# Will this change to a Trainium2 kernel pass its check?

The kernel runs 3 model parts in a row (opt350, modernb, gemma1b) on the 8 cores of one Trainium2 chip. It is written with Tile and Bass and kept as a source tree under src/, which a build step joins into one file. The check builds it, runs it in the instruction-level simulator with the race detector on, and compares the outputs with a reference. The source before the change passes.

## The change

~~~diff
--- a/src/common/exchange.py
+++ b/src/common/exchange.py
@@ -30,4 +30,8 @@
     def arrive(self, name):
         total, outs = self.sent.pop(name)
         self.cc.wait_inc(self.sems[name], total, acquire=outs)
+        if name in ("o_part0", "o_x11", "m_partf", "o_part1"):
+            with self.tc.tile_critical(name=f"probe_{name}"):
+                for k in range(2, 17, 2):
+                    self.tc.nc.sync.wait_ge(self.sems[name].sem, k)
 
~~~

## Review

The diff adds, for four names, a critical section of eight waits on the sync engine after the wait_inc in arrive. This read of src/common/exchange.py is to show how the semaphores are made, what total and outs are, and who increments the semaphores.

~~~text
$ cat -n src/common/exchange.py | sed -n '1,40p'
1	from concourse import mybir
2	from concourse.libnrt import CoreAddress, get_dma_mask_from_physical, logical_to_physical_core_id
3	from src.common.base import CORES, GROUPS
4	CORES_OF_NODE = 128
5	class Exchange:
6	    def __init__(self, ctx, names, outs):
7	        self.tc, self.names, self.sent = ctx.tc, names, {}
8	        self.outs = outs
9	    def open(self, stack):
10	        outs = [out for out in self.outs]
11	        self.cc = stack.enter_context(self.tc.collective(replica_groups=GROUPS, shared_outs=outs, sems=len(self.names)))
12	        self.sems = dict(zip(self.names, self.cc.sems))
13	    def send(self, name, out, in_, *, gather=None, scatter=None, sizes=None):
14	        inc = self.cc.remote_dma_broadcast_einops(out, in_, remote_sem=self.sems[name], repeat=gather, rearrange=scatter, sizes=sizes)
15	        total, outs = self.sent.get(name, (0, []))
16	        self.sent[name] = (total + inc, outs + [out])
17	    def collect(self, name, parts):
18	        sem, tc = self.sems[name], self.tc
19	        for arm in tc.SwitchCoreId([mybir.EngineType.Pool], n=CORES_OF_NODE):
20	            rank = arm.logical % CORES
21	            root = logical_to_physical_core_id(arm.logical - rank, arm.node_id_4)
22	            to = CoreAddress.from_physical(root)
23	            mask = get_dma_mask_from_physical(arm.pa.phys, root)
24	            for slot, in_ in parts:
25	                self.cc.remote_dma(slot(rank), in_, remote_sem=sem, pid=to.pnc, routing_id=to.rid, dma_engine_mask=mask)
26	            if rank == 0:
27	                senders = (logical_to_physical_core_id(arm.logical + r, arm.node_id_4) for r in range(CORES))
28	                total = sum(get_dma_mask_from_physical(sender, root).bit_count() for sender in senders)
29	                self.cc.wait_inc(sem, total * len(parts), acquire=[slot(r) for slot, _ in parts for r in range(CORES)])
30	    def arrive(self, name):
31	        total, outs = self.sent.pop(name)
32	        self.cc.wait_inc(self.sems[name], total, acquire=outs)
~~~

Lines 11-16 and 30-32 of exchange.py show that one semaphore per name is taken from the collective, that send adds the returned inc to a total, and that arrive waits for this total; they do not show the sizes of the increments. Which lines of src/ call arrive, send and collect, and with which names?

~~~text
$ grep -rnE '\.arrive\(|\.send\(|\.collect\(|Exchange\(|\.open\(|o_part|o_x1|m_part|tile_critical|wait_ge|nc\.sync' src
src/opt350/proj.py:8:    ctx.exchange.send(f"o_mix{b.i}", out, in_, scatter="R p (S t) -> S p R t", sizes=dict(S=8))
src/opt350/proj.py:9:    ctx.exchange.arrive(f"o_mix{b.i}")
src/opt350/proj.py:32:    t, x1T = A(f"o_x1Tg{i}"), A(f"o_x1T{i}")
src/opt350/proj.py:37:    ctx.exchange.send(f"o_x1{b.i}", ctx.arena(f"o_x1R{b.i}")[:], ctx.arena(f"o_x1T{b.i}")[:], gather="R p k t -> S p R k t")
src/opt350/proj.py:38:    ctx.exchange.arrive(f"o_x1{b.i}")
src/opt350/proj.py:43:    t, hat = A(f"o_x1g{i}"), A(f"o_hat{i}")
src/opt350/proj.py:45:    real.gpsimd.tensor_tensor(out=A(f"o_x1{i}")[:], in0=t[:], in1=A(f"o_b_a{i}")[:], op=ALU.add)
src/opt350/plan.py:37:        Buf(f"o_x1Tg{i}", (128, KC, b.own), BF16, f"o_proj{i}", f"o_proj{i}"),
src/opt350/plan.py:38:        Buf(f"o_x1T{i}", (128, KC, b.own), BF16, f"o_proj{i}", f"o_gather{i}"),
src/opt350/plan.py:39:        Buf(f"o_x1R{i}", (128, 8, KC, b.own), BF16, "o_qkv0", f"o_ffn{i}"),
src/opt350/plan.py:40:        Buf(f"o_x1g{i}", (128, w), BF16, f"o_gather{i}", f"o_gather{i}"),
src/opt350/plan.py:41:        Buf(f"o_x1{i}", (128, w), BF16, f"o_gather{i}", f"o_sum{i}"),
src/opt350/plan.py:43:        Buf(f"o_part{i}", (128, b.groups, D), BF16, f"o_ffn{i}", f"o_ffn{i}", over=f"o_x1R{i}"),
src/opt350/plan.py:44:        Buf(f"o_partR{i}", (128, b.groups, D), BF16, "o_qkv0", f"o_sum{i}"),
src/opt350/finish.py:8:    partR, x1, y = A(f"o_partR{i}"), A(f"o_x1{i}"), A(f"o_y{i}")
src/opt350/finish.py:26:    ctx.exchange.collect(f"y0{b.i}", [(slot, ctx.arena(f"o_y{b.i}")[:])])
src/opt350/finish.py:32:        ctx.nc.sync.dma_start(out=ctx.outs[0][b.cols, :], in_=ctx.y0[b.i][:, :])
src/opt350/ffn.py:12:    x1R, wup, hT = A(f"o_x1R{b.i}"), A("o_wup"), A(f"o_hT{b.i}")
src/opt350/ffn.py:22:    hT, w, part = A(f"o_hT{b.i}"), A("o_wdown"), A(f"o_part{b.i}")
src/opt350/ffn.py:34:    out, in_ = ctx.arena(f"o_partR{b.i}")[:], ctx.arena(f"o_part{b.i}")[:]
src/opt350/ffn.py:35:    ctx.exchange.send(f"o_part{b.i}", out, in_, scatter="R (S r) g c -> S (R r) g c", sizes=dict(S=8))
src/opt350/ffn.py:36:    ctx.exchange.arrive(f"o_part{b.i}")
src/opt350/load.py:15:        ctx.stream.load(f"o_x{i}", [(out[:, c], src[:, c]) for c in (slice(0, 512), slice(512, 1024))], (nc.sync, nc.scalar)[i])
src/opt350/load.py:18:        ctx.stream.load(f"o_w{name}", [(A(f"o_w{name}")[:], src)], (nc.scalar, nc.sync, nc.sync)[n])
src/gemma1b/finish.py:7:    ctx.exchange.collect("g_parts", [(lambda r: parts[:, r], ctx.arena("g_part")[:])])
src/gemma1b/ffn.py:11:    ctx.exchange.send("g_mix", mixR[:].rearrange("p r k b -> p r (k b)"), mixT[:].rearrange("p j c b -> p (j c b)"), gather="R p f -> S p R f")
src/gemma1b/ffn.py:12:    ctx.exchange.arrive("g_mix")
src/modernb/plan.py:11:    Buf("m_partf", (96, 256), BF16, "m_ffnf", "m_ffnf"),
src/modernb/plan.py:12:    Buf("m_partRf", (96, 8, 256), BF16, "o_qkv0", "m_sumf"),
src/modernb/plan.py:15:    Buf("m_part", (128, 3, D), BF16, "m_ffn", "m_ffn"),
src/modernb/plan.py:16:    Buf("m_partR", (128, 3, D), BF16, "switch", "m_sum"),
src/modernb/finish.py:8:    ctx.exchange.collect(f"y1{s.name}", [(slot(j), y[32 * j : 32 * j + own]) for j in range(ROWS.ranges)])
src/modernb/finish.py:13:            ctx.nc.sync.dma_start(out=ctx.outs[1][rows, :], in_=ctx.y1[rows, :])
src/modernb/ffn.py:52:    nc.vector.tensor_copy(out=A("m_partf")[:], in_=ps[:])
src/modernb/ffn.py:53:    ctx.exchange.send("m_partf", A("m_partRf")[:], A("m_partf")[:], gather="R p c -> S p R c")
src/modernb/ffn.py:54:    ctx.exchange.arrive("m_partf")
src/modernb/ffn.py:57:    nc, A, parts = ctx.nc, ctx.arena, ctx.arena("m_partRf")
src/modernb/ffn.py:67:        ctx.exchange.send("m_share", A(f"m_h2R{s.name}")[:], A(f"m_h2T{s.name}")[:], gather="R p k t -> S p R k t")
src/modernb/ffn.py:68:    ctx.exchange.arrive("m_share")
src/modernb/ffn.py:72:    nc, A, wd, part = ctx.nc, ctx.arena, ctx.arena("m_wdown"), ctx.arena("m_part")
(59 lines in all)
~~~

The same read left open how the collective's wait_inc is issued, on which engine, and whether the semaphore falls again afterwards. Where does lib/concourse define wait_inc, collective, tile_critical and remote_dma_broadcast_einops?

~~~text
$ grep -rnE 'def (wait_inc|collective|tile_critical|remote_dma_broadcast_einops|remote_dma_broadcast|wait_ge|wait_op)\b' lib/concourse
(library or docs, not printed)
~~~

The grep gave the senders: proj.py:37-38 for o_x1, opt350/ffn.py:35-36 for o_part, modernb/ffn.py:53-54 for m_partf. The library grep pointed to tile.py:727 for wait_inc, tile.py:952 for the broadcast and tile.py:2266 for collective. On which engine does wait_inc stand, and does it reset the semaphore?

~~~text
$ cat -n lib/concourse/tile.py | sed -n '715,790p'
(library or docs, not printed)
~~~

The same library grep pointed to tile_rust.pyi:849 for tile_critical. This read is to show which engines a critical section occupies, what it waits for and whether instructions inside it are ordered after an earlier wait on another engine.

~~~text
$ cat -n lib/concourse/tile_rust.pyi | sed -n '840,910p'
(library or docs, not printed)
~~~

The diff waits on sems[name].sem at thresholds 2 to 16, so the largest value decides whether the wait can end. The same grep pointed to tile.py:952 for the tile-level broadcast. What increment does it return?

~~~text
$ cat -n lib/concourse/tile.py | sed -n '950,1025p'
(library or docs, not printed)
~~~

tile.py:745-746 says the marker executes nothing by default, so the added eight waits are separate instructions; 1009 leaves the count to remote_sem_inc. The stub gave no semantics for critical sections. Open hazards: a partial count met by unordered increments, a total below 16, a section placed before its send. Where does the library report semaphore races and define the count?

~~~text
$ grep -rnE '[Ss]emaphore race|SemaphoreRace|semaphore_race|def remote_sem_inc|different increments|racing increments|partial (wait|count)|unordered increments|ambiguous' lib/concourse
(library or docs, not printed)
~~~

The stub at tile_rust.pyi:849-855 did not show on which engines a critical section blocks or how its instructions are ordered after the wait marker. Do the pages in docs/ state the rules for critical sections, semaphore races and the increments of a remote broadcast?

~~~text
$ grep -rnE 'tile_critical|critical section|race detector|semaphore race|remote_sem_inc|SemaphoreRace|happens.before' docs
(library or docs, not printed)
~~~

The docs grep pointed to programming-models/02-tile.md:118-140 for critical sections, to 324 for a wait on a kernel's own semaphore inside one and to 328 for a wait_inc inside one. What does the page say about entry without done=, the engines that take part, and a wait's position relative to the increment that it needs?

~~~text
$ cat -n docs/trainium-docs/programming-models/02-tile.md | sed -n '114,160p'
(library or docs, not printed)
~~~

The library grep placed SemaphoreRace in race_detector.pyi:42 and the increment in mybir.pyi:1175, but no rule was printed. Lines around 42 of the detector stub may say when a wait counts as racing with several increments; does this stub state it?

~~~text
$ cat -n lib/concourse/race_detector.pyi | sed -n '1,75p'
(library or docs, not printed)
~~~

The page says at 118-122 that, by default and without done=, the engines used in a section's body are held at its entry for, among other work, every wait_inc on a collective's sems that Tile has scheduled before it in the same context; the lines read of the detector stub state no rule for racing waits. The earlier grep pointed to 324 and 328 of this page. Can the section be scheduled ahead of the wait marker or send, and what orders it?

~~~text
$ cat -n docs/trainium-docs/programming-models/02-tile.md | sed -n '312,350p'
(library or docs, not printed)
~~~

Line 324 says of a kernel's own semaphore that Tile may place a wait inside a critical section ahead of the increment, which can hang; whether this reaches a collective's semaphore, and whether the marker is scheduled first here, is not settled by these lines. What do the pages say about a wait below the total while several senders increment one semaphore?

~~~text
$ grep -rnE '([Ss]emaphore|wait|count).{0,160}(in any order|different increments|which increment|whose increment|several (senders|peers|increments|engines|DMAs)|two (engines|DMAs|senders|increments)|intermediate|partial)|remote_sem.{0,120}(gains|increment)' docs
(nothing)
~~~

The last grep printed no line on waits below a total, so the detector's rule for partial counts stays unread, as do the increment size and the section's scheduled place. Of the hazards named, the partial waits weigh most, a hoisted section that stalls sync comes next. What does the check report for the changed kernel?

## Verdict

1. The change: exchange.py's arrive gains, for o_part0, o_x11, m_partf and o_part1, a critical section with sync waits for counts 2 to 16 on the name's semaphore.
2. Before: send (13-16) adds up the broadcast's increments, and arrive declares one wait for the whole total. tile.py:739-746 says that by default this marker itself executes nothing; this core's later accesses to the acquired buffers are held for the arrivals, among other instructions. A full total leaves no choice of increments.
3. Now: counts below the total can be met by whichever peers arrive first. The sends are at opt350/ffn.py:35, opt350/proj.py:37 and modernb/ffn.py:53; tile.py:1009 returns the increment, whose size was not read. It is likely 16, and a smaller total would hang.
4. Guard: 02-tile.md:118-120 holds the body's engines at the entry, by default and without done=, for every wait_inc on a collective's sems that Tile has scheduled before it in the same context. If the marker comes first, the added waits are likely harmless. Line 324 warns, for a kernel's own semaphore, that a wait in a section may be placed ahead of the increment, and the change adds no barrier between. This hazard is open and weighs most.
5. Deadlock: load.py:15 and 18 also give sync loads; a section placed ahead of a load that the send needs would hang. Open; it is likely that those loads are issued earlier.
6. Memory: the diff moves no tile, and the acquire list is unchanged.
7. The detector's rule was not found. Likely outcome: a section runs early and a partial wait is reported as met by unordered peers' increments.

Forecast: semaphore race.

## The check

~~~text
tile_stack_opt350_modernb_gemma1b.py: 39 modules, 2014 lines
E   concourse.bass_interp.WorkerRaceCondition: Worker process crashed during simulation: 1 (exit code 1), 2 (exit code 1), 3 (exit code 1), 4 (exit code 1), 5 (exit code 1), 6 (exit code 1), 7 (exit code 1), 8 (exit code 1)
E   Worker 1 raised bass_rust.SemaphoreRace: core 4 (I-976) increments semaphore 121:collective_2_88 from 2 to 4 and is ordered neither after SP (I-984)'s wait for it >= 2 nor after core 0 (I-976) (incremented it to 2), which that wait counted: on hardware it may land first and be what that wait saw instead.
E   (The other workers' errors are in this exception's `raised`, and on stderr.)
1 failed
~~~

## Finding the cause

The run answered with a semaphore race: core 4's I-976 is not ordered after SP's I-984 wait for at least 2, which core 0's I-976 had met. Which names, source lines and semaphores does check.log give for these instructions and for the other workers?

~~~text
$ grep -rnE 'SemaphoreRace|I-976|I-984|exchange\.py|ffn\.py|proj\.py|main\.py' check.log
31:bass_rust.SemaphoreRace: core 6 (I-976) increments semaphore 121:collective_2_88 from 2 to 4 and is ordered neither after SP (I-984)'s wait for it >= 2 nor after core 4 (I-976) (incremented it to 2), which that wait counted: on hardware it may land first and be what that wait saw instead.
47:bass_rust.SemaphoreRace: core 4 (I-976) increments semaphore 121:collective_2_88 from 2 to 4 and is ordered neither after SP (I-984)'s wait for it >= 2 nor after core 6 (I-976) (incremented it to 2), which that wait counted: on hardware it may land first and be what that wait saw instead.
63:bass_rust.SemaphoreRace: core 4 (I-976) increments semaphore 121:collective_2_88 from 2 to 4 and is ordered neither after SP (I-984)'s wait for it >= 2 nor after core 1 (I-976) (incremented it to 2), which that wait counted: on hardware it may land first and be what that wait saw instead.
79:bass_rust.SemaphoreRace: core 4 (I-976) increments semaphore 121:collective_2_88 from 2 to 4 and is ordered neither after SP (I-984)'s wait for it >= 2 nor after core 0 (I-976) (incremented it to 2), which that wait counted: on hardware it may land first and be what that wait saw instead.
95:bass_rust.SemaphoreRace: core 4 (I-976) increments semaphore 121:collective_2_88 from 2 to 4 and is ordered neither after SP (I-984)'s wait for it >= 2 nor after core 5 (I-976) (incremented it to 2), which that wait counted: on hardware it may land first and be what that wait saw instead.
111:bass_rust.SemaphoreRace: core 4 (I-976) increments semaphore 121:collective_2_88 from 2 to 4 and is ordered neither after SP (I-984)'s wait for it >= 2 nor after core 2 (I-976) (incremented it to 2), which that wait counted: on hardware it may land first and be what that wait saw instead.
127:bass_rust.SemaphoreRace: core 4 (I-976) increments semaphore 121:collective_2_88 from 2 to 4 and is ordered neither after SP (I-984)'s wait for it >= 2 nor after core 7 (I-976) (incremented it to 2), which that wait counted: on hardware it may land first and be what that wait saw instead.
143:bass_rust.SemaphoreRace: core 4 (I-976) increments semaphore 121:collective_2_88 from 2 to 4 and is ordered neither after SP (I-984)'s wait for it >= 2 nor after core 3 (I-976) (incremented it to 2), which that wait counted: on hardware it may land first and be what that wait saw instead.
158:E   Worker 1 raised bass_rust.SemaphoreRace: core 4 (I-976) increments semaphore 121:collective_2_88 from 2 to 4 and is ordered neither after SP (I-984)'s wait for it >= 2 nor after core 0 (I-976) (incremented it to 2), which that wait counted: on hardware it may land first and be what that wait saw instead.
~~~

Core 0 raised the semaphore to 2 and core 4 to 4, so one core adds 2 there; whether the total given to arrive equals the sum over 8 cores stays unread. Which lines of lib/concourse name remote_sem_inc, for which an earlier grep pointed to mybir.pyi:1175?

~~~text
$ grep -rnE 'remote_sem_inc|remote_sem_increment' lib/concourse
(library or docs, not printed)
~~~

The diff's section stands inside arrive, and the order of its callers around the sync loads is not printed yet. Which lines of src/ open the collective and switch branches?

~~~text
$ grep -rnE 'exchange\.open|exchange|tc\.(If|Switch|SwitchCoreId|collective|block|no_sync_barrier)|no_sync_barrier' src
src/opt350/proj.py:6:def exchange_mix(ctx, b):
src/opt350/proj.py:8:    ctx.exchange.send(f"o_mix{b.i}", out, in_, scatter="R p (S t) -> S p R t", sizes=dict(S=8))
src/opt350/proj.py:9:    ctx.exchange.arrive(f"o_mix{b.i}")
src/opt350/proj.py:37:    ctx.exchange.send(f"o_x1{b.i}", ctx.arena(f"o_x1R{b.i}")[:], ctx.arena(f"o_x1T{b.i}")[:], gather="R p k t -> S p R k t")
src/opt350/proj.py:38:    ctx.exchange.arrive(f"o_x1{b.i}")
src/opt350/finish.py:26:    ctx.exchange.collect(f"y0{b.i}", [(slot, ctx.arena(f"o_y{b.i}")[:])])
src/opt350/finish.py:31:    with ctx.tc.If(ctx.consts.pid == 0):
src/opt350/ffn.py:35:    ctx.exchange.send(f"o_part{b.i}", out, in_, scatter="R (S r) g c -> S (R r) g c", sizes=dict(S=8))
src/opt350/ffn.py:36:    ctx.exchange.arrive(f"o_part{b.i}")
src/gemma1b/finish.py:7:    ctx.exchange.collect("g_parts", [(lambda r: parts[:, r], ctx.arena("g_part")[:])])
src/gemma1b/ffn.py:6:def exchange_mix(ctx):
src/gemma1b/ffn.py:11:    ctx.exchange.send("g_mix", mixR[:].rearrange("p r k b -> p r (k b)"), mixT[:].rearrange("p j c b -> p (j c b)"), gather="R p f -> S p R f")
src/gemma1b/ffn.py:12:    ctx.exchange.arrive("g_mix")
src/modernb/finish.py:8:    ctx.exchange.collect(f"y1{s.name}", [(slot(j), y[32 * j : 32 * j + own]) for j in range(ROWS.ranges)])
src/modernb/finish.py:11:    with ctx.tc.If(ctx.consts.pid == 0):
src/modernb/ffn.py:53:    ctx.exchange.send("m_partf", A("m_partRf")[:], A("m_partf")[:], gather="R p c -> S p R c")
src/modernb/ffn.py:54:    ctx.exchange.arrive("m_partf")
src/modernb/ffn.py:67:        ctx.exchange.send("m_share", A(f"m_h2R{s.name}")[:], A(f"m_h2T{s.name}")[:], gather="R p k t -> S p R k t")
src/modernb/ffn.py:68:    ctx.exchange.arrive("m_share")
src/modernb/ffn.py:89:    ctx.exchange.send("m_part", A("m_partR")[:], part[:], scatter="R (S r) g c -> S (R r) g c", sizes=dict(S=8))
src/modernb/ffn.py:90:    ctx.exchange.arrive("m_part")
src/modernb/keys.py:10:    ctx.exchange.send("m_keys0", A("m_yall")[:], out[:], gather="R v c -> S (R v) c")
src/modernb/keys.py:13:    A, send, v = ctx.arena, ctx.exchange.send, ctx.arena(f"m_v{s.name}")
src/modernb/keys.py:19:def exchange(ctx, s):
src/modernb/keys.py:22:    ctx.exchange.send(name, ctx.arena(f"m_all{s.name}")[:], flat, gather="R p f -> S p R f")
src/modernb/keys.py:23:    ctx.exchange.arrive(name)
src/schedule.py:5:from src.common.exchange import Exchange
src/schedule.py:66:        "o_attn0": lambda: [attention.attend(ctx, B0.tiles), proj.exchange_mix(ctx, B0)],
src/schedule.py:80:        "o_mix1": lambda: [attend1c(), proj.exchange_mix(ctx, B1)],
src/schedule.py:83:        "m_keys0": lambda: [m_keys.exchange(ctx, SET0)],
src/schedule.py:97:        "g_swap": lambda: [g_ffn.exchange_mix(ctx)],
src/schedule.py:105:        "m_keys1": lambda: [m_keys.exchange(ctx, SET1)],
src/schedule.py:119:def opt_exchanges(ctx):
src/schedule.py:123:def last_exchanges(ctx):
src/schedule.py:133:    ctx.exchange = last_exchanges(ctx)
src/schedule.py:134:    ctx.exchange.open(ctx.collective)
src/schedule.py:165:        ctx.exchange = opt_exchanges(ctx)
src/schedule.py:166:        ctx.exchange.open(ctx.collective)
src/common/exchange.py:11:        self.cc = stack.enter_context(self.tc.collective(replica_groups=GROUPS, shared_outs=outs, sems=len(self.names)))
src/common/exchange.py:19:        for arm in tc.SwitchCoreId([mybir.EngineType.Pool], n=CORES_OF_NODE):
~~~

check.log lines 31 to 143 show each of eight workers failing alike: increments of 2, SP's wait for at least 2. The src grep shows Exchange opened at schedule.py:134 and 166. How do lines 60 to 139 open collectives and name the stages around them?

~~~text
$ cat -n src/schedule.py | sed -n '60,139p'
60	    ("g_mix", 3): "g_wdown g_wup",
61	}
62	def stages(ctx):
63	    attend1, attend1b, attend1c = attention.in_parts(ctx, B1)
64	    return {
65	        "o_qkv0": lambda: [ctx.consts.products(), qkv.transpose_x(ctx, B0), ctx.consts.more_products(), qkv.qkv(ctx, B0, ctx.columns.turn)],
66	        "o_attn0": lambda: [attention.attend(ctx, B0.tiles), proj.exchange_mix(ctx, B0)],
67	        "gains0": lambda: [load.early_gains(ctx, B0)],
68	        "gains1": lambda: [load.early_gains(ctx, B1)],
69	        "o_xT1": lambda: [qkv.transpose_x(ctx, B1)],
70	        "windows": lambda: [m_tables.windows(ctx)],
71	        "ropes": lambda: [m_tables.ropes(ctx)],
72	        "g_tables": lambda: [g_load.constants(ctx)],
73	        "o_qkv1": lambda: [qkv.qkv(ctx, B1)],
74	        "o_proj0": lambda: [proj.project(ctx, B0)],
75	        "o_gather0": lambda: [proj.gather_x1(ctx, B0)],
76	        "o_ffn0": lambda: [ffn.up(ctx, B0), ffn.down(ctx, B0), ffn.scatter_parts(ctx, B0)],
77	        "o_attn1": lambda: [attend1()],
78	        "o_attn1b": lambda: [attend1b()],
79	        "o_sum0": lambda: [finish.gains(ctx, B0), finish.finish(ctx, B0)],
80	        "o_mix1": lambda: [attend1c(), proj.exchange_mix(ctx, B1)],
81	        "m_norm0": lambda: [m_keys.send_fast_rows(ctx), m_qkv.norm(ctx, SET0)],
82	        "m_qkv0": lambda: [m_qkv.qkv(ctx, SET0)],
83	        "m_keys0": lambda: [m_keys.exchange(ctx, SET0)],
84	        "o_proj1": lambda: [proj.project(ctx, B1)],
85	        "o_gather1": lambda: [proj.gather_x1(ctx, B1)],
86	        "m_attnf": lambda: [m_attention.attend_fast(ctx)],
87	        "m_projf": lambda: [m_ffn.project(ctx, FAST)],
88	        "m_ffnf": lambda: [m_ffn.fast_ffn(ctx)],
89	        "m_sumf": lambda: [m_ffn.fast_sum(ctx)],
90	        "g_in": lambda: [g_qkv.take_input(ctx)],
91	        "g_keys": lambda: [g_load.transpose_keys(ctx)],
92	        "g_qkv": lambda: [g_qkv.qkv(ctx)],
93	        "g_rope": lambda: [g_qkv.rope(ctx)],
94	        "o_ffn1": lambda: [ffn.up(ctx, B1), ffn.down(ctx, B1), ffn.scatter_parts(ctx, B1)],
95	        "g_scores": lambda: [g_attention.scores(ctx), g_attention.softmax(ctx)],
96	        "g_mix": lambda: [g_attention.mix(ctx)],
97	        "g_swap": lambda: [g_ffn.exchange_mix(ctx)],
98	        "o_sum1": lambda: [finish.gains(ctx, B1), finish.finish(ctx, B1)],
99	        "m_norm1": lambda: [m_qkv.norm(ctx, SET1)],
100	        "room": lambda: [room()],
101	        "room2": lambda: [room()],
102	        "o_y00": lambda: [finish.send_y0(ctx, B0), finish.store_y0(ctx, B0)],
103	        "o_y01": lambda: [finish.send_y0(ctx, B1), finish.store_y0(ctx, B1)],
104	        "m_qkv1": lambda: [m_qkv.qkv(ctx, SET1)],
105	        "m_keys1": lambda: [m_keys.exchange(ctx, SET1)],
106	        "g_proj": lambda: [g_ffn.project(ctx)],
107	        "g_up": lambda: [g_ffn.up(ctx)],
108	        "g_down": lambda: [g_ffn.down(ctx), g_finish.gather(ctx)],
109	        "g_out": lambda: [g_finish.finish(ctx)],
110	        "m_attn1": lambda: [m_attention.attend(ctx, (SET0, SET1))],
111	        "switch": lambda: [switch(ctx)],
112	        "m_proj0": lambda: [m_ffn.project(ctx, SET0)],
113	        "m_share": lambda: [m_ffn.share(ctx)],
114	        "m_ffn": lambda: [m_ffn.ffn(ctx)],
115	        "m_sum": lambda: [m_ffn.sum_up(ctx)],
116	        "m_proj1": lambda: [m_ffn.project(ctx, SET1)],
117	        "m_out": lambda: [m_finish.send_y1(ctx, SET0), m_finish.send_y1(ctx, SET1), m_finish.store_y1(ctx)],
118	    }
119	def opt_exchanges(ctx):
120	    A, ctx.y0 = ctx.arena, finish.y0_buffers(ctx)
121	    outs = [A(f"o_{n}{b.i}")[:] for n in ("mixR", "x1R", "partR") for b in BLOCKS] + [A(n)[:] for n in ("m_all0", "m_vall0", "m_yall", "m_partRf")]
122	    return Exchange(ctx, ["o_mix0", "o_x10", "o_part0", "m_keys0", "o_mix1", "o_x11", "o_part1", "m_partf", "y00"], outs + [ctx.y0[0][:, :]])
123	def last_exchanges(ctx):
124	    A, ctx.y1 = ctx.arena, m_finish.y1_buffer(ctx)
125	    ctx.nc.real.gpsimd.memset(A("g_parts")[:], 0.0)
126	    outs = [A(n)[:] for n in ("m_all1", "m_vall1", "g_mixR", "g_parts", "m_h2R0", "m_h2R1", "m_partR")] + [ctx.y0[1][:, :], ctx.y1[:, :]]
127	    return Exchange(ctx, ["g_mix", "m_keys1", "g_parts", "m_share", "m_part", "y01", "y10", "y11"], outs)
128	START = 17.2
129	def room():
130	    yield FREE
131	def switch(ctx):
132	    ctx.collective.close()
133	    ctx.exchange = last_exchanges(ctx)
134	    ctx.exchange.open(ctx.collective)
135	    yield FREE
136	def first_loads(ctx):
137	    ctx.consts = Consts(ctx)
138	    load.load_x(ctx)
139	    ctx.nc.scalar.preload_act_table_set("natural_log_exp_and_others")
~~~

The same grep shows the first opening at schedule.py:166. Where do the loads stand around it?

~~~text
$ cat -n src/schedule.py | sed -n '140,190p'
140	    load.load_rest_of_x(ctx)
141	    load.load_rows(ctx)
142	    load.load_wo(ctx)
143	    ctx.consts.core_number()
144	    for b in BLOCKS:
145	        load.load_own(ctx, b)
146	    m_tables.load_rope(ctx)
147	    load.load_ffn(ctx)
148	    g_load.load_vectors(ctx)
149	    m_tables.picks(ctx)
150	    m_tables.gaps(ctx)
151	    m_load.queue(ctx)
152	    g_load.queue(ctx)
153	def run(tc, ins, outs, stack):
154	    arena = Arena(tc, opt_plan.BUFS + m_plan.BUFS + g_plan.BUFS, PHASE_OF)
155	    arena.open(stack)
156	    ctx = SimpleNamespace(tc=tc, nc=Meter(tc.nc), ins=ins, outs=outs, arena=arena, m={})
157	    ctx.stream, ctx.lanes = Stream(ctx), Lanes(ctx)
158	    ctx.pipeline = [Steps(ctx), Pipeline(ctx, "main")]
159	    make = stages(ctx)
160	    order = lambda lane: [(name, whole(make[name])) for row in PHASES for name in row[lane].split()]
161	    with ordered(tc), ExitStack() as ctx.collective:
162	        first_loads(ctx)
163	        arena.traced |= {"o_load"}
164	        arena.now = PHASE_OF["o_qkv0"]
165	        ctx.exchange = opt_exchanges(ctx)
166	        ctx.exchange.open(ctx.collective)
167	        main = order(2)
168	        start, main = main[:2], main[2:]
169	        ctx.lanes.run({"fast": [], "main": start, "side": []}, REQUIRES)
170	        ctx.lanes.at_least(START)
171	        ctx.lanes.ready["fast"] = START + FLIGHTS["o_mix0"]
172	        ctx.lanes.run({"fast": order(1), "main": main, "side": order(3)}, REQUIRES, TURNS, LOADS)
173	        assert not ctx.stream.queue, list(ctx.stream.queue)
174	def whole(make):
175	    for gen in make():
176	        yield from gen
~~~

The grep of check.log printed the race sentences without a source line. Do the lines before the first worker's error name the source line of SP's I-984, or only interpreter frames?

~~~text
$ cat -n check.log | sed -n '1,34p'
1	INFO:   [tile-sched] seeded slot tags at schedule_block entry: 222
2	INFO: coresim phase load the stock activation tables: 1.09s wall, 0.74s cpu in this process
3	INFO: coresim shared blob: 0.04GiB/core x 8 cores = 0.33GiB (poisoned at alloc) less 0.16GiB of inputs used in place; top mems: gemma1b_w_q=0.00GiB, gemma1b_w_o=0.00GiB, gemma1b_v_past=0.00GiB, gemma1b_k_past=0.00GiB, opt350_w_o=0.00GiB, gemma1b_w_up=0.00GiB, gemma1b_w_gate=0.00GiB, gemma1b_w_down=0.00GiB; the run needs 0.2GiB (extra 0.0GiB), 0.2GiB fits
4	INFO: coresim phase allocate and poison shared mems (89 mems): 0.08s wall, 0.42s cpu in this process
5	INFO: forking 8 workers one after another
6	Worker: 1, cores: [0]
7	Worker: 2, cores: [1]
8	Worker: 3, cores: [2]
9	Worker: 4, cores: [3]
10	Worker: 5, cores: [4]
11	Worker: 6, cores: [5]
12	Worker: 7, cores: [6]
13	Worker: 8, cores: [7]
14	INFO: coresim phase fork 8 workers: 0.14s wall, 0.13s cpu in this process
15	INFO: coresim phase copy 0.1 GB of inputs into 8 cores (0.2 GB used in place): 0.02s wall, 0.03s cpu in this process
16	Worker 5 failed:
31	bass_rust.SemaphoreRace: core 6 (I-976) increments semaphore 121:collective_2_88 from 2 to 4 and is ordered neither after SP (I-984)'s wait for it >= 2 nor after core 4 (I-976) (incremented it to 2), which that wait counted: on hardware it may land first and be what that wait saw instead.
32	Worker 7 failed:
~~~

Of check.log lines 16 to 31 the listing prints only 16 and 31, with no source line for I-984. schedule.py:161 wraps the tracing in ordered(tc), which bears on whether the section keeps its traced place behind the send. Where is ordered defined, and which helpers of the tree shape the order?

~~~text
$ grep -rnE 'ordered|priority|no_sync|add_manual_dep|issue_after' src
src/schedule.py:6:from src.common.lanes import END, FLIGHTS, FREE, Lanes, Meter, ordered
src/schedule.py:161:    with ordered(tc), ExitStack() as ctx.collective:
src/common/stream.py:30:                ctx.tc.add_manual_dep(section, after.ins.name, info, reason="pace of the weight stream")
src/common/lanes.py:140:def ordered(tc):
~~~

schedule.py:131-134 closes the first collective and opens the last, so a sync wait must not meet a lowered or reused semaphore. Which lines of tile.py touch semaphore reuse and REBASE?

~~~text
$ grep -rnE 'REBASE|inc_expected|_not_settled|rebase' lib/concourse/tile.py
(library or docs, not printed)
~~~

The grep shows ordered at lanes.py:140 and a section with a manual dependency at stream.py:30; the tile.py matches show no rule that lowers a plain exchange semaphore. Does ordered keep traced order on each engine?

~~~text
$ cat -n src/common/lanes.py | sed -n '130,165p'
130	            return
131	        ctx = self.ctx
132	        ones = ctx.consts.ones[:].unsqueeze(1).to_broadcast([128, 4, 128])
133	        ps = ctx.arena.idle_bank()
134	        ctx.nc.ready, ctx.nc.last = 0.0, None
135	        n = min(int(gap / 0.5), WARM_MOST)
136	        for _ in range(n):
137	            ctx.nc.real.tensor.matmul(out=ps[:].rearrange("p (k c) -> p k c", k=4), lhsT=ctx.consts.ident[:], rhs=ones, start=True, stop=True)
138	        self.filled = ctx.nc.last_pe
139	        ctx.nc.busy["tensor"] += 0.25 * n
140	def ordered(tc):
141	    E = mybir.EngineType
142	    return tc.manual_schedule(engines={E.PE, E.Activation, E.DVE})
143	def skewed(meter, n, *stages):
144	    begun, done = False, {}
145	    for r in range(n + stages[-1][0]):
146	        for delay, stage in reversed(stages):
147	            unit = r - delay
148	            if 0 <= unit < n:
149	                if begun:
150	                    yield FREE
151	                meter.ready = max(meter.ready, done.get(unit, 0.0))
152	                stage(unit)
153	                if meter.last is not None:
154	                    done[unit] = meter.busy[meter.last] + HOP
155	                begun = True
~~~

Line 30 of stream.py, printed by the same grep, adds a manual dependency between a section and the instruction after, with the pace of the weight stream as its reason. Which engines do these loads use, and would a sync wait for arrivals in front of them hold something that the send needs?

~~~text
$ cat -n src/common/stream.py | sed -n '1,50p'
1	from concourse import mybir
2	from src.common.base import P
3	from src.common.lanes import At, columns
4	RUN = 512
5	RING = 12
6	RATE = 0.26e6
7	ISSUE = 0.4
8	START = 2.0
9	def split(cols, most=RUN):
10	    return next(r for r in range(min(most, cols), 0, -1) if cols % r == 0)
11	def matrix(out, src, rows=P):
12	    cols = src.shape[1]
13	    r = split(cols)
14	    view = src.rearrange("(k p) c -> p k c", p=rows)
15	    return [(out[:, :, at : at + r], view[:, :, at : at + r]) for at in range(0, cols, r)]
16	class Stream:
17	    def __init__(self, ctx):
18	        self.ctx, self.n, self.done, self.arrival, self.queue = ctx, 0, START, {}, {}
19	        self.ring = [ctx.tc.alloc_semaphore(f"stream{i}") for i in range(RING)]
20	    def load(self, name, transfers, engine=None, after=None):
21	        ctx, sem = self.ctx, self.ring[self.n % RING]
22	        self.n += 1
23	        engine = engine or ctx.nc.sync
24	        size = sum(columns(out) for out, _ in transfers) * transfers[0][0].shape[0] * 2
25	        self.done = self.arrival[name] = max(self.done, ctx.nc.busy["tensor"] + 2.0) + max(size / RATE, ISSUE * len(transfers))
26	        with ctx.tc.tile_critical(name=f"load_{name}", done={(sem, 16 * len(transfers)): [ctx.arena(name)[:]]}):
27	            if after is not None:
28	                section = ctx.tc.active_crit_inst
29	                info = mybir.DependencyInfo(mybir.DependencyClass.Sync, mybir.DependencyReason.DATA)
30	                ctx.tc.add_manual_dep(section, after.ins.name, info, reason="pace of the weight stream")
31	            for out, in_ in transfers:
32	                engine.dma_start(out=out, in_=in_).then_inc(sem, 16)
33	    def later(self, name, make):
34	        self.queue[name] = make
35	    def emit(self, name):
36	        arena, make = self.ctx.arena, self.queue.pop(name)
37	        here, arena.now = arena.now, arena.phase_of[arena.bufs[name].born]
38	        self.load(name, make(), after=self.ctx.nc.last_pe)
39	        arena.now = here
40	    def need(self, *names):
41	        assert not any(name in self.queue for name in names), f"{names} are needed before schedule.LOADS starts them"
42	        return At(max(self.arrival[name] for name in names))
~~~

lanes.py:140-142 keeps traced order on PE, Activation and DVE, with SP not in the set; stream.py:23 sends loads to sync by default. What held loads the send needs was not settled by these lines. Does one sync wait for the summed total cure the race without a hang?

The message names semaphore 121, collective_2_88, and SP's I-984, a wait for at least 2. One core's I-976 raised it from 0 to 2; another core's I-976, which is not ordered after that wait, raised it from 2 to 4. check.log shows the same for all eight workers, with other first senders. The wait comes from the loop that the change put into exchange.py's arrive, with k from 2 to 16. Each core's broadcast in send adds 2, and the detector found two senders unordered, so which increment meets a threshold below the total depends on arrival. The wait for 2 is therefore ambiguous, and likely those for 4 to 14 too. A wait for the total that send sums in exchange.py:15-16, likely 16 here, can be met by the complete set of increments and by no smaller set.

~~~diff
--- a/src/common/exchange.py
+++ b/src/common/exchange.py
@@ -32,6 +32,5 @@
         self.cc.wait_inc(self.sems[name], total, acquire=outs)
         if name in ("o_part0", "o_x11", "m_partf", "o_part1"):
             with self.tc.tile_critical(name=f"probe_{name}"):
-                for k in range(2, 17, 2):
-                    self.tc.nc.sync.wait_ge(self.sems[name].sem, k)
+                self.tc.nc.sync.wait_ge(self.sems[name].sem, total)
 
~~~

The semaphore race likely disappears, since one wait for the full total leaves no choice of increments, and the check likely passes. The remaining risk is a hang: sync may stall in front of a load that a peer's send needs, because SP is not in the manually ordered engines.

~~~text
tile_stack_opt350_modernb_gemma1b.py: 39 modules, 2013 lines
Relative error of output 0 in the simulator: 4.240e-03
Relative error of output 1 in the simulator: 6.574e-03
Relative error of output 2 in the simulator: 9.404e-03
1 passed
~~~

## Why

For four names the change made arrive in src/common/exchange.py wait on sync for 2, 4 and so on up to 16 of a semaphore that several cores raise. The run raised SemaphoreRace on all eight workers: on worker 1, core 0's I-976 brought semaphore 121, collective_2_88, to 2, which SP's wait for at least 2 counted; core 4's I-976 raised it to 4, ordered neither after that wait nor after core 0's increment. With one sync wait for total in the loop's place, the check passed. The runs do not test the thresholds from 4 to 14 separately. In these runs a wait for a part of the cores' unordered increments failed, while arrive held when it asked for nothing short of the total that send had summed.

Read before the verdict: src/common/exchange.py:1-40, lib/concourse/tile.py:715-790, lib/concourse/tile_rust.pyi:840-910, lib/concourse/tile.py:950-1025, docs/trainium-docs/programming-models/02-tile.md:114-160, lib/concourse/race_detector.pyi:1-75, docs/trainium-docs/programming-models/02-tile.md:312-350.
